# Will this change to a Trainium2 kernel pass its check?

The kernel runs 3 model parts in a row (ast, sdxl, stablelm) on the 8 cores of one Trainium2 chip. It is written with Tile and Bass and kept as a source tree under src/, which a build step joins into one file. The check builds it, runs it in the instruction-level simulator with the race detector on, and compares the outputs with a reference. The source before the change passes.

## The change

~~~diff
--- a/src/ast/attention.py
+++ b/src/ast/attention.py
@@ -1,4 +1,4 @@
-from src.ast import config as cfg, mlp
+from src.ast import config as cfg, mlp, weights
 from src.common import heads, products, qkv, rows
 from src.common.banks import Banks
 from src.common.follow import Follow
@@ -20,11 +20,13 @@
             here = slice(at, at + size)
             ahead.added(at, size, s.do("dve", env.nc.vector.tensor_copy, x[:, here], env.tile("a.xin")[:, here]))
         ahead.end()
+        weights.pick(s, 0)
         heads.prepare(s)
 def gather(env, i):
     Gathered(env, f"a{i}.1", cfg.COLS, cfg.GATHER_WAVES).send()
 def attend(env, i, cols):
-    source, weight = Gathered(env, f"a{i}.1", cfg.COLS, cfg.GATHER_WAVES), env.tile(f"a{i}.wqkv")
+    source = Gathered(env, f"a{i}.1", cfg.COLS, cfg.GATHER_WAVES)
+    weight = env.tile(f"a{i}.wqkv")[:].rearrange("p k j c -> p k (j c)")
     outs = [env.tile(f"a{i}.mu{u}") for u in range(3)]
     with Section(env, f"a{i}_attention") as s:
         banks = Banks(env)
--- a/src/ast/layer.py
+++ b/src/ast/layer.py
@@ -1,7 +1,8 @@
 from src.ast import attention, config as cfg, mlp, weights
 from src.common import consts, publish
+from src.common.follow import Also
 def loads(env):
-    parts = (("wqkv", weights.qkv), ("wof", weights.out), ("wup", weights.up), ("wdown", weights.down))
+    parts = (("wpair", weights.qkv), ("wof", weights.out), ("wup", weights.up), ("wdown", weights.down))
     return [(f"a{i}.{name}", lambda i=i, make=make: make(env, i)) for i in range(cfg.LAYERS) for name, make in parts]
 def stages(env, next_norm):
     cols = weights.Vectors(env)
@@ -9,7 +10,7 @@
         "setup": lambda: setup(env, cols),
         "a.vectors": lambda: cols.load(),
         "a.publish": lambda: publish.rows(env, env.outs[0], env.tile("y0")[:], env.tile("y0.all")[:]),
-        "a0.sum": lambda: mlp.add(env, 0, attention.follow(env, 1, cols)),
+        "a0.sum": lambda: mlp.add(env, 0, Also(attention.follow(env, 1, cols), lambda s: weights.pick(s, 1))),
         "a1.sum": lambda: mlp.add(env, 1, next_norm()),
     }
     for i in range(cfg.LAYERS):
--- a/src/ast/plan.py
+++ b/src/ast/plan.py
@@ -5,13 +5,14 @@
 from src.common.shapes import BF16, CORES, F32, HEAD, PART, SHARD
 FIRST_COLUMNS = cfg.LAYERS * 2 * cfg.COLS
 COLUMNS = cfg.LAYERS * (2 * cfg.COLS + 3 + cfg.HIDDEN)
-WAVES = (3, 2, 1)
+WAVES = (2, 2, 2)
 def layer(i):
     a = f"a{i}"
     before, early = (("setup", "setup"), ("a0.sum", "a0.mnorm"))[i]
     first, attn, mlp = (("setup", "a0.qkv", "a0.qkv"), ("a0.qkv", "a1.qkv", "a1.qkv"))[i]
     return [
-        Buffer(f"{a}.wqkv", [PART, cfg.COLS, 6 * HEAD], BF16, first, f"{a}.qkv"),
+        Buffer(f"{a}.wpair", [PART, cfg.COLS, 3, 3 * HEAD], BF16, first, before),
+        Buffer(f"{a}.wqkv", [PART, cfg.COLS, 3, 2 * HEAD], BF16, before, f"{a}.qkv"),
         Buffer(f"{a}.wof", [HEAD, CORES, cfg.WIDTH], BF16, attn, f"{a}.out"),
         Buffer(f"{a}.wos", [HEAD, CORES // 2, cfg.WIDTH], BF16, attn, f"{a}.out"),
         Buffer(f"{a}.wup", [PART, cfg.COLS, cfg.HIDDEN * PART], BF16, mlp, f"{a}.up"),
--- a/src/ast/weights.py
+++ b/src/ast/weights.py
@@ -6,13 +6,12 @@
 def split(env):
     return PairSplit(env, cfg.WHOLE * HEAD)
 def qkv(env, i):
-    pair, tile, loads = split(env), env.tile(f"a{i}.wqkv"), []
-    for j, name in enumerate("kqv"):
-        view = env.ins[f"ast_w_{name}"][i].rearrange("(k p) c -> p k c", p=PART)
-        at = 2 * j * HEAD
-        loads.append((tile[:, :, at : at + HEAD], pair.mine(view)))
-        loads.append((tile[:, :, at + HEAD : at + 2 * HEAD], pair.middle(view)))
-    return loads
+    tile = env.tile(f"a{i}.wpair")
+    return [(tile[:, :, j, :], env.ins[f"ast_w_{name}"][i].rearrange("(k p) c -> p k c", p=PART)) for j, name in enumerate("kqv")]
+def pick(s, i):
+    env, pair, raw, mine = s.env, split(s.env), s.env.tile(f"a{i}.wpair"), s.env.tile(f"a{i}.wqkv")
+    s.do("dve", env.nc.vector.tensor_copy, mine[:, :, :, :HEAD], pair.mine(raw[:]))
+    s.do("dve", env.nc.vector.tensor_copy, mine[:, :, :, HEAD:], pair.middle(raw[:]))
 def out(env, i):
     view = env.ins["ast_w_o"][i].rearrange("(j h e) c -> h e j c", h=3, e=HEAD)
     whole, middle = env.tile(f"a{i}.wof"), env.tile(f"a{i}.wos")
--- a/src/common/follow.py
+++ b/src/common/follow.py
@@ -24,6 +24,17 @@
             banks = BANKS[i % 2]
             places, tokens = self.norm.turn(self.normed, ks, banks, applied[i])
             self.norm.spread(ks, places, tokens, banks, self.columns, self.gain, self.bias, self.pick)
+class Also:
+    def __init__(self, follow, work):
+        self.follow, self.work = follow, work
+    def begin(self, s, banks):
+        self.s = s
+        self.follow.begin(s, banks)
+    def added(self, at, size, token):
+        self.follow.added(at, size, token)
+    def end(self):
+        self.follow.end()
+        self.work(self.s)
 class FollowRounded(Follow):
     def __init__(self, env, x, y, *rest, **more):
         super().__init__(env, x, *rest, **more)
--- a/src/sdxl/plan.py
+++ b/src/sdxl/plan.py
@@ -38,7 +38,7 @@
         *memory(),
         *cross(),
         Buffer("s.x", [SHARD, cfg.WIDTH], F32, "s.norm", "s.sum"),
-        Buffer("s.wqkv", [PART, cfg.COLS, 3 * cfg.MINE], BF16, "a1.qkv", "s.qkv"),
+        Buffer("s.wqkv", [PART, cfg.COLS, 3 * cfg.MINE], BF16, "a1.up", "s.qkv"),
         Buffer("s.wof", [PART, CORES, cfg.WIDTH], BF16, "s.qkv", "s.out"),
         Buffer("s.wos", [HEAD, CORES // 2, cfg.WIDTH], BF16, "s.qkv", "s.out"),
         Buffer("s.wgate", [PART, cfg.COLS, cfg.HIDDEN * PART], BF16, "s.out", "s.up"),
~~~

## Review

The change moves the pair selection of the query, key and value weights from the load into two vector copies. This look lists the files of the source tree.

~~~text
$ wc -l src/*
     1 src/NAME
    63 src/ast/attention.py
    22 src/ast/config.py
    25 src/ast/layer.py
    33 src/ast/mlp.py
    40 src/ast/plan.py
    46 src/ast/weights.py
   206 src/build.py
    64 src/common/arena.py
    19 src/common/banks.py
    35 src/common/columns.py
    24 src/common/consts.py
    14 src/common/env.py
    44 src/common/exchange.py
    53 src/common/follow.py
    30 src/common/gathered.py
    42 src/common/heads.py
    20 src/common/matmul.py
    42 src/common/mlp.py
    46 src/common/norm.py
    28 src/common/products.py
     4 src/common/project.py
     9 src/common/publish.py
    34 src/common/qkv.py
    22 src/common/rows.py
    70 src/common/section.py
    18 src/common/shapes.py
    54 src/common/shares.py
    32 src/common/softmax.py
    18 src/common/stream.py
   100 src/common/units.py
    47 src/main.py
    16 src/schedule.py
    54 src/sdxl/attention.py
    22 src/sdxl/config.py
    84 src/sdxl/cross.py
    33 src/sdxl/layer.py
    29 src/sdxl/memory.py
    33 src/sdxl/mlp.py
    58 src/sdxl/plan.py
    36 src/sdxl/weights.py
    56 src/stablelm/attention.py
    88 src/stablelm/causal.py
    16 src/stablelm/config.py
    15 src/stablelm/layer.py
    40 src/stablelm/plan.py
    62 src/stablelm/project.py
    48 src/stablelm/rotary.py
    19 src/stablelm/weights.py
  2014 total
~~~

The change gives new buffer lifetimes in src/ast/plan.py, in buffer lines that end in two stage names. This look reads the arena: how are addresses assigned?

~~~text
$ cat -n src/common/arena.py | sed -n '1,64p'
1	from src.common.shapes import F32
2	ALIGN = 64
3	class Buffer:
4	    def __init__(self, name, shape, dtype, first, last):
5	        self.name, self.shape, self.dtype = name, shape, dtype
6	        self.first, self.last = first, last
7	        size = 4 if dtype == F32 else 2
8	        for n in shape[1:]:
9	            size *= n
10	        self.bytes = -(-size // ALIGN) * ALIGN
11	        self.offset = None
12	def place(buffers, stages):
13	    number = {s: i for i, s in enumerate(stages)}
14	    spans = {b.name: (number[b.first], number[b.last]) for b in buffers}
15	    length = {name: hi - lo for name, (lo, hi) in spans.items()}
16	    orders = (
17	        lambda b: (-length[b.name], -b.bytes),
18	        lambda b: (-b.bytes, -length[b.name]),
19	        lambda b: -b.bytes * (length[b.name] + 1),
20	        lambda b: (length[b.name] < len(stages) // 2, -b.bytes),
21	        lambda b: (length[b.name] < len(stages) // 2, spans[b.name][0], -b.bytes),
22	        lambda b: (length[b.name] < len(stages) // 4, -b.bytes, spans[b.name][0]),
23	    )
24	    key = min(orders, key=lambda key: fit(sorted(buffers, key=key), spans))
25	    return fit(sorted(buffers, key=key), spans)
26	def fit(ordered, spans):
27	    done, top = [], 0
28	    for b in ordered:
29	        lo, hi = spans[b.name]
30	        busy = sorted((o.offset, o.offset + o.bytes) for o in done if spans[o.name][0] <= hi and lo <= spans[o.name][1])
31	        at = 0
32	        for start, end in busy:
33	            if at + b.bytes <= start:
34	                break
35	            at = max(at, end)
36	        b.offset = at
37	        done.append(b)
38	        top = max(top, at + b.bytes)
39	    return top
40	class Arena:
41	    def __init__(self, tc, stack, buffers, stages, limit):
42	        used = place(buffers, stages)
43	        assert used <= limit, f"SBUF plan takes {used} of {limit} bytes per partition"
44	        self.used, self.buffers, self.live = used, {b.name: b for b in buffers}, {}
45	        assert len(self.buffers) == len(buffers)
46	        self.by_tensor, self.turn = {}, dict.fromkeys(GROUPS, 0)
47	        self.pool = stack.enter_context(tc.sbuf_pool(name="arena", bufs=1))
48	        self.psum_pool = stack.enter_context(tc.psum_pool(name="banks", bufs=1))
49	    def known(self, tile):
50	        self.by_tensor[tile[:].tensor.name] = tile
51	        return tile
52	    def tile(self, name):
53	        if name not in self.live:
54	            b = self.buffers[name]
55	            self.live[name] = self.known(self.pool.tile(b.shape, b.dtype, name=name.replace(".", "_"), offset=b.offset))
56	        return self.live[name]
57	    def banks(self, first, shape, dtype=F32):
58	        return self.known(self.psum_pool.tile(shape, dtype, name=f"bank{first}", offset=first * BANK_BYTES))
59	    def psum(self, group, shape, dtype=F32):
60	        firsts = GROUPS[group]
61	        self.turn[group] += 1
62	        return self.banks(firsts[self.turn[group] % len(firsts)], shape, dtype)
63	BANK_BYTES = 2048
64	GROUPS = {"wide": (0, 2), "one": (4, 5, 6, 7)}
~~~

The new pick in weights.py uses PairSplit.mine and PairSplit.middle on a tile, where the old code used them on an input view. This look reads heads.py: where do those methods take their offset from?

~~~text
$ cat -n src/common/heads.py | sed -n '1,42p'
1	from concourse import bass
2	from src.common.arena import Buffer
3	from src.common.shapes import BF16, CORES, HEAD, PART, SHARD, TOKENS
4	SLOTS = 4
5	HALF = SHARD // 2
6	UNIT = CORES * HALF
7	UNITS = 5
8	SCALE = 0.125
9	LOW, HIGH = slice(0, HEAD), slice(HEAD, PART)
10	def buffers(first, last):
11	    return [
12	        Buffer("q", [PART, UNITS, UNIT], BF16, first, last),
13	        Buffer("k", [PART, SLOTS, TOKENS], BF16, first, last),
14	        Buffer("v", [PART, TOKENS // PART, SLOTS, PART], BF16, first, last),
15	        *(Buffer(f"vt{i}", [PART, TOKENS], BF16, first, last) for i in (0, 1)),
16	    ]
17	def prepare(s):
18	    tile, memset = s.env.tile, s.env.nc.vector.memset
19	    zero = s.do("dve", memset, tile("k")[HEAD:], 0.0)
20	    s.do("dve", memset, tile("k")[HEAD : HEAD + 1], 1.0, needs=(zero,))
21	    s.do("dve", memset, tile("q")[HEAD:], 0.0)
22	    s.do("dve", memset, tile("v")[:, :, :, HEAD:], 1.0)
23	def clear_maxima(env):
24	    env.nc.vector.memset(env.tile("q")[HEAD : HEAD + 1], 0.0)
25	class PairSplit:
26	    def __init__(self, env, whole):
27	        self.env, self.whole = env, whole
28	    def mine(self, view):
29	        at = self.env.odd * (self.whole + HEAD)
30	        return view[..., bass.ds(at, self.whole)]
31	    def middle(self, view):
32	        return view[..., self.whole : self.whole + HEAD]
33	def turn_values(env, vt, slots, cuts):
34	    rows = vt.shape[0]
35	    turned = env.arena.psum("one", [PART, len(cuts), rows], BF16)
36	    for b, (at, size) in enumerate(cuts):
37	        env.nc.tensor.transpose(turned[:size, b, :], vt[:, at : at + size], env.tile("ident")[:rows, :rows])
38	    whole = sum(size == cuts[0][1] for _, size in cuts)
39	    for parts, part in ((cuts[0][1], slice(0, whole)), (cuts[-1][1], slice(whole, len(cuts)))):
40	        if part.start < part.stop:
41	            src = turned[:parts, part, :].rearrange("p b (n e) -> p b n e", e=HEAD)
42	            env.nc.vector.tensor_copy(env.tile("v")[:parts, part, slots, :HEAD], src)
~~~

The new pick calls s.do on the vector engine inside a Section. This look reads section.py: how does a Section track dependencies, and what happens at its start and end?

~~~text
$ cat -n src/common/section.py | sed -n '1,70p'
1	ENGINES = ("pe", "act", "dve", "pool")
2	class Token:
3	    def __init__(self, engine, value):
4	        self.engine, self.value = engine, value
5	class Semaphores:
6	    def __init__(self, env, sets=2):
7	        self.sets = [{e: env.tc.alloc_semaphore(f"section{i}_{e}") for e in ENGINES} for i in range(sets)]
8	        self.turn = 0
9	    def take(self):
10	        self.turn += 1
11	        return self.sets[self.turn % len(self.sets)]
12	class Section:
13	    def __init__(self, env, name):
14	        self.env, self.name, self.sems = env, name, env.semaphores.take()
15	        nc = env.nc
16	        self.queues = {"pe": nc.tensor, "act": nc.scalar, "dve": nc.vector, "pool": nc.gpsimd}
17	        self.count, self.seen, self.tiles = dict.fromkeys(ENGINES, 0), {}, {}
18	        self.last = {e: {} for e in ENGINES}
19	        self.open = {e: set() for e in ENGINES}
20	    def __enter__(self):
21	        self.done = {}
22	        self.body = self.env.tc.tile_critical(name=self.name, done=self.done)
23	        self.body.__enter__()
24	        return self
25	    def __exit__(self, *error):
26	        assert error[0] or not any(self.open.values()), f"{self.name}: the last matmul does not count"
27	        for engine in ENGINES:
28	            for name, value in self.last[engine].items():
29	                self.done.setdefault((self.sems[engine], value), []).append(self.tiles[name][:])
30	            if self.count[engine]:
31	                self.done.setdefault((self.sems[engine], self.count[engine]), [])
32	        return self.body.__exit__(*error)
33	    def need(self, engine, *tokens):
34	        for token in tokens:
35	            if token is not None and self.seen.get((engine, token.engine), 0) < token.value:
36	                self.queues[engine].wait_ge(self.sems[token.engine], token.value)
37	                self.seen[engine, token.engine] = token.value
38	    def touch(self, engine, aps):
39	        for ap in aps:
40	            name = getattr(getattr(ap, "tensor", None), "name", None)
41	            if name in self.env.arena.by_tensor:
42	                self.tiles[name] = self.env.arena.by_tensor[name]
43	                self.open[engine].add(name)
44	    def mark(self, engine, instruction):
45	        instruction.then_inc(self.sems[engine], 1)
46	        self.count[engine] += 1
47	        for name in self.open[engine]:
48	            self.last[engine][name] = self.count[engine]
49	        self.open[engine].clear()
50	        return Token(engine, self.count[engine])
51	    def do(self, engine, call, *args, needs=(), **kwargs):
52	        if engine == "pool" and self.count[engine]:
53	            needs = (*needs, Token(engine, self.count[engine]))
54	        self.need(engine, *needs)
55	        self.touch(engine, (*args, *kwargs.values()))
56	        return self.mark(engine, call(*args, **kwargs))
57	    def matmul(self, out, lhs, rhs, start=True, stop=True, needs=(), mark=False):
58	        self.need("pe", *needs)
59	        self.touch("pe", (out, lhs, rhs))
60	        instruction = self.env.nc.tensor.matmul(out, lhsT=lhs, rhs=rhs, start=start, stop=stop)
61	        return self.mark("pe", instruction) if mark else None
62	    def accumulate(self, out, pairs, needs=(), start=True, stop=True, mark=True):
63	        last, token = len(pairs) - 1, None
64	        for i, (lhs, rhs) in enumerate(pairs):
65	            token = self.matmul(out, lhs, rhs, start and i == 0, stop and i == last, needs if i == 0 else (), mark and i == last)
66	        return token
67	    def warm(self, out, count, needs=()):
68	        zeros = self.env.tile("zeros")
69	        for i in range(count):
70	            self.matmul(out, zeros[:, : out.shape[0]], zeros[:, : out.shape[1]], needs=needs, mark=i == count - 1)
~~~

The stage names in the buffers need an order, and the stage order decides which load runs where. This look reads schedule.py: what is the sequence of stages, and how are the loads placed among them?

~~~text
$ cat -n src/schedule.py | sed -n '1,16p'
1	STAGES = (
2	    ["setup", "a0.norm", "a.vectors", "a0.qkv", "a0.attn", "s.vectors", "l.vectors", "a0.out", "a0.mnorm", "a0.up", "a0.down", "s.columns", "a0.sum"]
3	    + ["a1.norm", "s.memory", "a1.qkv", "a1.attn", "a1.out", "a1.mnorm", "a1.up", "a1.down", "a1.sum"]
4	    + ["s.norm", "s.heads", "l.tables", "s.qkv", "s.attn", "s.out", "a.publish", "s.cross", "s.cout", "s.mnorm", "s.up", "s.down", "s.sum"]
5	    + ["l.norm", "s.publish", "l.qkv", "l.attn", "l.out", "l.end"]
6	)
7	FIRST, LAST = STAGES[0], STAGES[-1]
8	def run(env, work, loads):
9	    assert set(work) == set(STAGES), set(work) ^ set(STAGES)
10	    for stage in STAGES:
11	        before = env.stream.signals
12	        with env.nc.named_scope(stage):
13	            work[stage]()
14	            for name, make in loads:
15	                if env.arena.buffers[name].first == stage:
16	                    env.stream.load(name.replace(".", "_"), make(), env.stream.signals if env.stream.signals > before else 0)
~~~

The attention file calls the new pick within a Section and hands a rearranged weight view on. This look reads the file before the change: where do the added copies stand?

~~~text
$ cat -n src/ast/attention.py | sed -n '1,63p'
1	from src.ast import config as cfg, mlp
2	from src.common import heads, products, qkv, rows
3	from src.common.banks import Banks
4	from src.common.follow import Follow
5	from src.common.gathered import Gathered
6	from src.common.heads import HIGH, LOW
7	from src.common.products import Job
8	from src.common.section import Section
9	from src.common.shapes import CORES, PART, even_pieces
10	from src.common.units import Attention, Unit
11	def follow(env, i, cols):
12	    columns = Gathered(env, f"a{i}.1", cfg.COLS, cfg.GATHER_WAVES)
13	    at = i * cfg.COLS
14	    return Follow(env, env.tile("a.x")[:], env.tile(f"a{i}.n1")[:], "work0", cfg.EPS, columns.mine, columns.size, lambda k: cols.col("g_a", at + k), lambda k: cols.col("b_a", at + k))
15	def first(env, cols):
16	    ahead, x = follow(env, 0, cols), env.tile("a.x")
17	    with Section(env, "a0_norm") as s:
18	        ahead.begin(s, Banks(env))
19	        for at, size in even_pieces(cfg.WIDTH, 512):
20	            here = slice(at, at + size)
21	            ahead.added(at, size, s.do("dve", env.nc.vector.tensor_copy, x[:, here], env.tile("a.xin")[:, here]))
22	        ahead.end()
23	        heads.prepare(s)
24	def gather(env, i):
25	    Gathered(env, f"a{i}.1", cfg.COLS, cfg.GATHER_WAVES).send()
26	def attend(env, i, cols):
27	    source, weight = Gathered(env, f"a{i}.1", cfg.COLS, cfg.GATHER_WAVES), env.tile(f"a{i}.wqkv")
28	    outs = [env.tile(f"a{i}.mu{u}") for u in range(3)]
29	    with Section(env, f"a{i}_attention") as s:
30	        banks = Banks(env)
31	        s.warm(banks.flat(3), cfg.WARM[i])
32	        made, columns = {}, [slice(j * PART, (j + 1) * PART) for j in range(3)]
33	        jobs = [Job(weight, columns[j], bank, lambda token, j=j: made.update({j: token})) for j, bank in enumerate((4, 6, 2))]
34	        products.run(s, banks, source.group, jobs, source.rounds(), begun=env.stream.signal)
35	        if i == 0:
36	            turned = cols.rest.turn_in(s, banks.flat(0))
37	            banks.release(0, 1, turned)
38	            s.need("act", turned)
39	            s.need("dve", turned)
40	        keys = [qkv.key(s, banks, 4, part, slot, made[0], cols.col("b_k", i, part)) for slot, part in enumerate((LOW, HIGH))]
41	        queries = [qkv.query(s, banks, 6, part, unit, half, made[1], cols.col("b_q", i, part)) for unit, part, half in ((0, LOW, 0), (1, LOW, 1), (2, HIGH, None))]
42	        banks.release(4, 2, *keys)
43	        banks.release(6, 2, *queries)
44	        units = [Unit(u, slot, outs[u], (queries[u],), (keys[slot],), ()) for u, slot in enumerate((0, 0, 1))]
45	        work = Attention(s, banks, units)
46	        work.ahead(0, 0)
47	        ready = qkv.value(s, banks, 2, PART, slice(0, 2), made[2], env.tile("vt0"), (6, 7), cols.col("b_v", i), lambda: work.ahead(0, 1))
48	        work.ahead(0, 2)
49	        for unit in units:
50	            unit.ready_v = ready
51	        work.run()
52	def send(env, i):
53	    outs = [env.tile(f"a{i}.mu{u}") for u in range(3)]
54	    whole, middle = env.tile(f"a{i}.mf"), env.tile(f"a{i}.ms")
55	    env.exchange.swap([[(whole[:, :, h, :], outs[h][:]) for h in (0, 1)], [(middle[:], outs[2][:])]])
56	def out(env, i, cols):
57	    heads.clear_maxima(env)
58	    whole = env.tile(f"a{i}.mf")[:].rearrange("e r h t -> e r (h t)")
59	    middle = env.tile(f"a{i}.ms")[:].rearrange("e (j h) t -> e j (h t)", h=2)
60	    wof, wos = env.tile(f"a{i}.wof"), env.tile(f"a{i}.wos")
61	    early = [(whole[:, r, :], wof[:, r, :]) for r in range(CORES)]
62	    late = [(middle[:, j, :], wos[:, j, :]) for j in range(CORES // 2)]
63	    rows.project(env, f"a{i}_out", env.tile("a.x")[:], early, late, env.tile("a.bo")[:, i, :], mlp.follow(env, i, cols), warm=(cfg.WARM_OUT, cfg.WARM_NORM))
~~~

schedule.py lines 13 to 16 run the stage work first and issue its loads after it; section.py shows do adds no wait on a load itself. This look reads layer.py: does the setup stage call attention.first, so that pick would precede the load of a0.wpair?

~~~text
$ cat -n src/ast/layer.py | sed -n '1,25p'
1	from src.ast import attention, config as cfg, mlp, weights
2	from src.common import consts, publish
3	def loads(env):
4	    parts = (("wqkv", weights.qkv), ("wof", weights.out), ("wup", weights.up), ("wdown", weights.down))
5	    return [(f"a{i}.{name}", lambda i=i, make=make: make(env, i)) for i in range(cfg.LAYERS) for name, make in parts]
6	def stages(env, next_norm):
7	    cols = weights.Vectors(env)
8	    work = {
9	        "setup": lambda: setup(env, cols),
10	        "a.vectors": lambda: cols.load(),
11	        "a.publish": lambda: publish.rows(env, env.outs[0], env.tile("y0")[:], env.tile("y0.all")[:]),
12	        "a0.sum": lambda: mlp.add(env, 0, attention.follow(env, 1, cols)),
13	        "a1.sum": lambda: mlp.add(env, 1, next_norm()),
14	    }
15	    for i in range(cfg.LAYERS):
16	        for name, stage in (("qkv", attention.attend), ("out", attention.out), ("up", mlp.forward)):
17	            work[f"a{i}.{name}"] = lambda i=i, stage=stage: stage(env, i, cols)
18	        for name, stage in (("norm", attention.gather), ("attn", attention.send), ("mnorm", mlp.gather), ("down", mlp.send)):
19	            work[f"a{i}.{name}"] = lambda i=i, stage=stage: stage(env, i)
20	    return work
21	def setup(env, cols):
22	    env.nc.sync.dma_start(out=env.tile("a.xin")[:], in_=env.ins["ast_x"][:, :])
23	    consts.load(env)
24	    cols.load_first()
25	    attention.first(env, cols)
~~~

layer.py line 25 puts attention.first inside setup, and schedule.py lines 13 to 16 issue the a0.wpair load afterwards; a late load is now a hazard. If pick runs before the load in program order, the reaction of the build or the simulator matters. This look greps the library: which lines treat a read of a tile that was not written before it?

~~~text
$ grep -rnE '[Uu]ninit|unwritten|never written|not written|before (it is |being |any )?writ|no writer|without a write|read-before|never been written' lib/concourse
(library or docs, not printed)
~~~

The library grep showed an uninitialised-read switch, default on, in bass_interp_rust.pyi lines 453 to 465. The pages in docs describe Tile's treatment of tiles. This look greps them: what do they say of a read of a tile with no earlier write, at the build or in the simulator?

~~~text
$ grep -rnE '[Uu]ninit|unwritten|never written|not written|before (it is |being |any )?writ|no writer|stale|NaN|tile_critical' docs
(library or docs, not printed)
~~~

The docs grep pointed to 02-tile.md lines 118 to 140 on critical sections and the done argument. This look reads them: on what does a section with done wait before its body, and is a read of a tile with no write treated?

~~~text
$ cat -n docs/trainium-docs/programming-models/02-tile.md | sed -n '114,175p'
(library or docs, not printed)
~~~

For a section with done=, 02-tile.md line 153 has Tile hold each body instruction back behind prior work that touches its tensors. A dynamic vector read may be a hazard too: heads.py line 29 takes the offset of mine from env.odd. This look reads qkv.py, which attention.py imports: which engine reads a dynamic slice there?

~~~text
$ cat -n src/common/qkv.py | sed -n '1,34p'
1	from src.common.gathered import GROUP
2	from src.common.heads import HALF, SCALE
3	from src.common.products import pair, wide
4	from src.common.shapes import ACT, ALU, HEAD, PART, SHARD, TOKENS
5	def key(s, banks, bank, rows, slot, made, bias=None):
6	    out = wide(s.env.tile("k")[:HEAD, slot, :])
7	    return evacuate(s, out, pair(banks, bank, rows), bias, made)
8	def evacuate(s, out, src, bias, *needs):
9	    if bias is None:
10	        return s.do("act", s.env.nc.scalar.copy, out, src, needs=needs)
11	    return s.do("act", s.env.nc.scalar.activation, out, src, ACT.Identity, bias=bias, needs=needs)
12	def query(s, banks, bank, rows, unit, half, made, bias=None):
13	    env = s.env
14	    out = env.tile("q")[:HEAD, unit, :].rearrange("p (g r t) -> p g r t", r=GROUP, t=HALF)
15	    src = pair(banks, bank, rows).rearrange("p g (r t) -> p g r t", t=SHARD)
16	    src = env.columns(src, env.odd * HALF, HALF) if half is None else src[..., half * HALF : (half + 1) * HALF]
17	    if bias is None:
18	        return s.do("dve", env.nc.vector.tensor_scalar_mul, out, src, SCALE, needs=(made,))
19	    return s.do("dve", env.nc.vector.tensor_scalar, out=out, in0=src, scalar1=bias, scalar2=SCALE, op0=ALU.add, op1=ALU.mult, needs=(made,))
20	def value(s, banks, bank, rows, slots, made, vt, spare, bias=None, between=lambda: None):
21	    env, half = s.env, TOKENS // PART // 2
22	    flat = evacuate(s, wide(vt[:rows, :]), pair(banks, bank, slice(0, rows)), bias, made)
23	    banks.release(bank, 2, flat)
24	    between()
25	    tokens = []
26	    for i, bank in enumerate(spare):
27	        out = banks.flat(bank)[:, : half * rows].rearrange("p (b n) -> p b n", n=rows)
28	        for b in range(half):
29	            at = (i * half + b) * PART
30	            turned = s.matmul(out[:, b, :], vt[:rows, at : at + PART], env.tile("ident")[:rows, :rows], needs=(flat, *banks.needs(bank)), mark=b == half - 1)
31	        dst = env.tile("v")[:, i * half : (i + 1) * half, slots, :HEAD]
32	        tokens.append(s.do("act", env.nc.scalar.copy, dst, out.rearrange("p b (n e) -> p b n e", e=HEAD), needs=(turned,)))
33	        banks.release(bank, 1, tokens[-1])
34	    return tokens
~~~

The library grep pointed to bass_interp_rust.pyi lines 453 to 465 for the read check. This look reads them: what exactly does the simulator treat as an error when a tile holds unwritten bytes or those of another tensor?

~~~text
$ cat -n lib/concourse/bass_interp_rust.pyi | sed -n '440,475p'
(library or docs, not printed)
~~~

bass_interp_rust.pyi lines 461 to 463 say that, with the check at its default, a read of unwritten bytes raises. The order in layer.py and schedule.py puts pick ahead of the a0.wpair load.

## Verdict

1. The change loads raw weights into wpair and lets two vector copies in pick fill wqkv.
2. Before, the load wrote a0.wqkv at the end of stage setup, and attend read it in stage a0.qkv, later in schedule.py lines 2 to 6.
3. Now pick(s, 0) stands in attention.first, which layer.py line 25 calls inside setup. schedule.py lines 13 to 16 run the stage's work first and then issue its loads. The copies therefore precede the a0.wpair load in program order. For a section with done=, 02-tile.md line 153 orders each body instruction behind prior work that touches its tensors; this load is later work. Section.do adds no wait on a load either. The copies read unwritten bytes, which the simulator rejects by default (bass_interp_rust.pyi lines 461 to 463).
4. Layer 1 is ordered: its load belongs to a0.qkv, its pick to a0.sum.
5. Dynamic slice on the vector engine: qkv.py lines 16 to 19 use env.odd there already; closed.
6. Shared bytes: wpair and wqkv overlap in their stage, so arena.py line 30 keeps them apart; closed.
7. Open: the arena total, the s.wqkv load's go count, and whether Tile blocks a read ahead of a first write, perhaps as a deadlock. The bad read weighs most.

Forecast: bad read.

## The check

~~~text
tile_stack_ast_sdxl_stablelm.py: 46 modules, 1865 lines
E   concourse.bass_interp.WorkerFailure: Worker process crashed during simulation: 1 (exit code 1), 2 (exit code 1), 3 (exit code 1), 4 (exit code 1), 5 (exit code 1), 6 (exit code 1), 7 (exit code 1), 8 (exit code 1)
E   Worker 1 raised RuntimeError: Attempt to read data for sbuf tensor a0_wpair_183 (id: 24) accessed memory that's uninitialized [len(self.mem_ids) = 217]
E   caused by RuntimeError: in instruction I-185: OpDebugInfo(OpDebugInfoData { op_name: None, tensorizer_id: None, filename: Some("tile_stack_ast_sdxl_stablelm.py"), lineno: Some(143), bass_funcname: Some("common_section__Section.do"), kernel_name: Some("test_tile_stack_ast_sdxl_stablelm:timed_kernel/setup"), 
E   (The other workers' errors are in this exception's `raised`, and on stderr.)
1 failed
~~~

## Finding the cause

The check raised an uninitialized read of a0_wpair in stage setup at Section.do, so the question whether Tile blocks such a read is settled: no build stop. The cure issues that load before attention.first. This look reads products.py: do its jobs accept the rearranged weight view of attend?

~~~text
$ cat -n src/common/products.py | sed -n '1,28p'
1	import itertools
2	from src.common.gathered import GROUP
3	from src.common.shapes import SHARD
4	PIECE = GROUP * SHARD
5	class Job:
6	    def __init__(self, weight, cols, bank, done):
7	        self.weight, self.cols, self.bank, self.done = weight, cols, bank, done
8	        self.rows = cols.stop - cols.start
9	def run(s, banks, moving, jobs, rounds, ready=lambda k: (), beside=iter(()), begun=None):
10	    for part in rounds:
11	        last = part is rounds[-1]
12	        for job in jobs:
13	            for i in (0, 1):
14	                out = banks.flat(job.bank + i)[: job.rows, :PIECE]
15	                for k in part:
16	                    begin, end = part is rounds[0] and k == part[0], last and k == part[-1]
17	                    needs = (*ready(k), *(banks.needs(job.bank + i) if begin else ()))
18	                    made = s.matmul(out, job.weight[:, k, job.cols], moving(k, i), begin, end, needs, end and i == 1)
19	                    if begun and last:
20	                        begun = begun()
21	                for other in itertools.islice(beside, 1):
22	                    other()
23	            if last:
24	                job.done(made)
25	def pair(banks, bank, rows):
26	    return banks.view(bank, 2)[rows, :, :PIECE]
27	def wide(ap):
28	    return ap.rearrange("p (i n) -> p i n", n=PIECE)
~~~

The down projection in common/mlp.py fills the parts whose sizes WAVES sets to (2, 2, 2). This look reads that file: does any line depend on the wave sizes?

~~~text
$ cat -n src/common/mlp.py | sed -n '1,42p'
1	from src.common import products
2	from src.common.products import Job, pair, wide
3	from src.common.shapes import ACT, ALU, PART, SHARD
4	PAIRS = (0, 2, 4, 6)
5	class Hidden:
6	    def __init__(self, s, banks, tile):
7	        self.s, self.env, self.banks, self.tile, self.ready = s, s.env, banks, tile, {}
8	    def block(self, m):
9	        return wide(self.tile[:, m, :])
10	    def gelu(self, m, bank, bias):
11	        def done(made):
12	            token = self.s.do("act", self.env.nc.scalar.activation, self.block(m), pair(self.banks, bank, slice(0, PART)), ACT.Gelu_apprx_tanh, bias=bias, needs=(made,))
13	            self.ready[m] = (token,)
14	            self.banks.release(bank, 2, token)
15	        return done
16	    def gate(self, m, bank, bias):
17	        def done(made):
18	            here, nc = self.block(m), self.env.nc
19	            needs = (made, *self.ready[m])
20	            token = self.s.do("dve", nc.vector.scalar_tensor_tensor, out=here, in0=pair(self.banks, bank, slice(0, PART)), scalar=bias, in1=here, op0=ALU.add, op1=ALU.mult, needs=needs)
21	            self.ready[m] = (token,)
22	            self.banks.release(bank, 2, token)
23	        return done
24	def up(s, banks, source, depth, jobs):
25	    for first in range(0, len(jobs), len(PAIRS)):
26	        rounds = [range(depth)] if first else source.rounds()
27	        products.run(s, banks, source.group, jobs[first : first + len(PAIRS)], rounds, begun=None if first else s.env.stream.signal)
28	def down(s, banks, hidden, weight, depth, shares, turn):
29	    env = s.env
30	    env.nc.scalar.preload_act_table_set(SOFTMAX_TABLE)
31	    def moving(k, i):
32	        return hidden.tile[:, k, i * products.PIECE : (i + 1) * products.PIECE]
33	    for c in range(sum(shares.waves)):
34	        bank = PAIRS[(turn + c) % len(PAIRS)]
35	        dst = shares.part(c).rearrange("p (i s) t -> p i s t", i=2)
36	        def done(made, bank=bank, dst=dst, c=c):
37	            src = pair(banks, bank, slice(0, PART)).rearrange("p i (s t) -> p i s t", t=SHARD)
38	            engine, copy = (("dve", env.nc.vector.tensor_copy), ("act", env.nc.scalar.copy))[c % 2]
39	            token = s.do(engine, copy, dst, src, needs=(made,))
40	            banks.release(bank, 2, token)
41	        products.run(s, banks, moving, [Job(weight, slice(c * PART, (c + 1) * PART), bank, done)], [range(depth)], lambda k: hidden.ready[k])
42	SOFTMAX_TABLE = "natural_log_exp_and_others"
~~~

The load list in layer.py carries wpair for both layers, and the cure would take the first one out. This look greps src: which lines name wpair, wqkv and stream.load?

~~~text
$ grep -rnE 'wpair|wqkv|stream\.load|stream\.signal' src
src/sdxl/layer.py:6:        ("s.wqkv", lambda: weights.qkv(env)),
src/sdxl/plan.py:41:        Buffer("s.wqkv", [PART, cfg.COLS, 3 * cfg.MINE], BF16, "a1.up", "s.qkv"),
src/sdxl/attention.py:18:    source, weight = Gathered(env, "s.1", cfg.COLS, cfg.GATHER_WAVES), env.tile("s.wqkv")
src/sdxl/attention.py:26:        products.run(s, banks, source.group, [job(0, 4), job(1, 6), job(2, 2)], source.rounds(), begun=env.stream.signal)
src/sdxl/weights.py:15:    tile = env.tile("s.wqkv")
src/sdxl/weights.py:36:        env.stream.load("s_vectors", self.loads + rows, env.stream.signals)
src/schedule.py:11:        before = env.stream.signals
src/schedule.py:16:                    env.stream.load(name.replace(".", "_"), make(), env.stream.signals if env.stream.signals > before else 0)
src/common/mlp.py:27:        products.run(s, banks, source.group, jobs[first : first + len(PAIRS)], rounds, begun=None if first else s.env.stream.signal)
src/common/rows.py:19:                env.stream.signal()
src/ast/layer.py:5:    parts = (("wpair", weights.qkv), ("wof", weights.out), ("wup", weights.up), ("wdown", weights.down))
src/ast/plan.py:14:        Buffer(f"{a}.wpair", [PART, cfg.COLS, 3, 3 * HEAD], BF16, first, before),
src/ast/plan.py:15:        Buffer(f"{a}.wqkv", [PART, cfg.COLS, 3, 2 * HEAD], BF16, before, f"{a}.qkv"),
src/ast/attention.py:29:    weight = env.tile(f"a{i}.wqkv")[:].rearrange("p k j c -> p k (j c)")
src/ast/attention.py:36:        products.run(s, banks, source.group, jobs, source.rounds(), begun=env.stream.signal)
src/ast/weights.py:9:    tile = env.tile(f"a{i}.wpair")
src/ast/weights.py:12:    env, pair, raw, mine = s.env, split(s.env), s.env.tile(f"a{i}.wpair"), s.env.tile(f"a{i}.wqkv")
src/ast/weights.py:42:        env.stream.load("a_vectors", self.rest.loads + rows, 0)
src/stablelm/layer.py:3:    return [("l.wqkv", lambda: weights.qkv(env)), ("l.wo", lambda: weights.out(env))]
src/stablelm/project.py:29:        at, weight = "kqv".index(kind) * cfg.MINE + j * PART, self.env.tile("l.wqkv")
src/stablelm/plan.py:31:        Buffer("l.wqkv", [PART, cfg.COLS, 3 * cfg.MINE], BF16, "s.up", "l.qkv"),
src/stablelm/weights.py:7:    tile = env.tile("l.wqkv")
src/stablelm/weights.py:18:        env.stream.load("l_vectors", self.loads + rotary.sources(env), env.stream.signals)
~~~

The moved load would follow consts.load and cols.load_first on the sync queue. This look reads consts.py: does anything in it occupy the sync queue?

~~~text
$ cat -n src/common/consts.py | sed -n '1,24p'
1	import numpy as np
2	from src.common.arena import Buffer
3	from src.common.shapes import BF16, F32, PART
4	EPS = {"eps5": 1e-5, "eps6": 1e-6}
5	NEVER = -1e30
6	def buffers(first, last):
7	    return [
8	        Buffer("ident", [PART, PART], BF16, first, last),
9	        Buffer("ident_raw", [PART, PART], F32, first, first),
10	        Buffer("ones", [PART, PART], BF16, first, last),
11	        Buffer("zeros", [PART, 512], BF16, first, last),
12	        Buffer("eps5", [PART, 1], F32, first, last),
13	        Buffer("eps6", [PART, 1], F32, first, last),
14	    ]
15	def load(env):
16	    nc = env.nc
17	    raw, ident = env.tile("ident_raw"), env.tile("ident")
18	    table = nc.inline_tensor(np.eye(PART, dtype=np.float32), name="ident_table")
19	    nc.sync.dma_start(out=raw[:], in_=table[:, :])
20	    nc.vector.tensor_copy(ident[:], raw[:])
21	    nc.vector.memset(env.tile("ones")[:], 1.0)
22	    nc.vector.memset(env.tile("zeros")[:], 0.0)
23	    for name, value in EPS.items():
24	        nc.vector.memset(env.tile(name)[:], value)
~~~

The printed error names a0_wpair and stage setup. This look greps the whole check.log for other failures: do all workers report the same tile, or is another tensor named as well?

~~~text
$ grep -rnE 'uninitialized|RuntimeError|conflict|Race' check.log
23:RuntimeError: in instruction I-185: OpDebugInfo(OpDebugInfoData { op_name: None, tensorizer_id: None, filename: Some("tile_stack_ast_sdxl_stablelm.py"), lineno: Some(143), bass_funcname: Some("common_section__Section.do"), kernel_name: Some("test_tile_stack_ast_sdxl_stablelm:timed_
39:RuntimeError: Attempt to read data for sbuf tensor a0_wpair_183 (id: 24) accessed memory that's uninitialized [len(self.mem_ids) = 217]
41:RuntimeError: in instruction I-185: OpDebugInfo(OpDebugInfoData { op_name: None, tensorizer_id: None, filename: Some("tile_stack_ast_sdxl_stablelm.py"), lineno: Some(143), bass_funcname: Some("common_section__Section.do"), kernel_name: Some("test_tile_stack_ast_sdxl_stablelm:timed_
57:RuntimeError: Attempt to read data for sbuf tensor a0_wpair_183 (id: 24) accessed memory that's uninitialized [len(self.mem_ids) = 217]
59:RuntimeError: in instruction I-185: OpDebugInfo(OpDebugInfoData { op_name: None, tensorizer_id: None, filename: Some("tile_stack_ast_sdxl_stablelm.py"), lineno: Some(143), bass_funcname: Some("common_section__Section.do"), kernel_name: Some("test_tile_stack_ast_sdxl_stablelm:timed_
75:RuntimeError: Attempt to read data for sbuf tensor a0_wpair_183 (id: 24) accessed memory that's uninitialized [len(self.mem_ids) = 217]
77:RuntimeError: in instruction I-185: OpDebugInfo(OpDebugInfoData { op_name: None, tensorizer_id: None, filename: Some("tile_stack_ast_sdxl_stablelm.py"), lineno: Some(143), bass_funcname: Some("common_section__Section.do"), kernel_name: Some("test_tile_stack_ast_sdxl_stablelm:timed_
93:RuntimeError: Attempt to read data for sbuf tensor a0_wpair_183 (id: 24) accessed memory that's uninitialized [len(self.mem_ids) = 217]
95:RuntimeError: in instruction I-185: OpDebugInfo(OpDebugInfoData { op_name: None, tensorizer_id: None, filename: Some("tile_stack_ast_sdxl_stablelm.py"), lineno: Some(143), bass_funcname: Some("common_section__Section.do"), kernel_name: Some("test_tile_stack_ast_sdxl_stablelm:timed_
111:RuntimeError: Attempt to read data for sbuf tensor a0_wpair_183 (id: 24) accessed memory that's uninitialized [len(self.mem_ids) = 217]
113:RuntimeError: in instruction I-185: OpDebugInfo(OpDebugInfoData { op_name: None, tensorizer_id: None, filename: Some("tile_stack_ast_sdxl_stablelm.py"), lineno: Some(143), bass_funcname: Some("common_section__Section.do"), kernel_name: Some("test_tile_stack_ast_sdxl_stablelm:timed
129:RuntimeError: Attempt to read data for sbuf tensor a0_wpair_183 (id: 24) accessed memory that's uninitialized [len(self.mem_ids) = 217]
[cut]
~~~

Each error line shown from check.log names a0_wpair or Section.do; products.py line 18 indexes the weight view by block and columns, and common/mlp.py line 33 takes the sum of the waves. Line 16 of schedule.py still issues the load after setup. Does placing that load before attention.first let the check pass?

The message names an uninitialized read of a0_wpair in stage setup, from Section.do. The added line weights.pick(s, 0) in attention.first brings it about: layer.py calls attention.first inside setup, while schedule.py lines 13 to 16 issue the a0.wpair load only after the stage's work. In program order the two vector copies come first and the load second, so Tile has no earlier write for the copies to wait on (02-tile.md line 153). Before the change the a0.wqkv load also stood after setup, but its reader, attend, stood three stages later. Layer 1 has its load in a0.qkv and its pick in a0.sum, so it has the right order.

~~~diff
--- a/src/ast/layer.py
+++ b/src/ast/layer.py
@@ -3,7 +3,7 @@
 from src.common.follow import Also
 def loads(env):
     parts = (("wpair", weights.qkv), ("wof", weights.out), ("wup", weights.up), ("wdown", weights.down))
-    return [(f"a{i}.{name}", lambda i=i, make=make: make(env, i)) for i in range(cfg.LAYERS) for name, make in parts]
+    return [(f"a{i}.{name}", lambda i=i, make=make: make(env, i)) for i in range(cfg.LAYERS) for name, make in parts if (i, name) != (0, "wpair")]
 def stages(env, next_norm):
     cols = weights.Vectors(env)
     work = {
@@ -23,5 +23,6 @@
     env.nc.sync.dma_start(out=env.tile("a.xin")[:], in_=env.ins["ast_x"][:, :])
     consts.load(env)
     cols.load_first()
+    env.stream.load("a0_wpair", weights.qkv(env, 0), 0)
     attention.first(env, cols)
 
~~~

The load of a0.wpair now precedes the section a0_norm in program order, so Tile adds the wait of the first copy on the load's semaphore. The uninitialized read should be gone, and the check should likely pass with outputs equal to the reference within its tolerance.

~~~text
tile_stack_ast_sdxl_stablelm.py: 46 modules, 1866 lines
Relative error of output 0 in the simulator: 3.863e-03
Relative error of output 1 in the simulator: 4.690e-03
Relative error of output 2 in the simulator: 4.702e-03
1 passed
~~~

The fix was run again with one part left out at a time (lines of the changed kernel):
- src/ast/layer.py:6: not needed, the check passes without it.
- src/ast/layer.py:26: needed, the last part left.

What is left of the fix, which passes:

~~~diff
--- a/src/ast/layer.py
+++ b/src/ast/layer.py
@@ -23,5 +23,6 @@
     env.nc.sync.dma_start(out=env.tile("a.xin")[:], in_=env.ins["ast_x"][:, :])
     consts.load(env)
     cols.load_first()
+    env.stream.load("a0_wpair", weights.qkv(env, 0), 0)
     attention.first(env, cols)
 
~~~

## Why

The change adds weights.pick(s, 0) to attention.first, which layer.py calls inside setup, while schedule.py issues the a0.wpair load only after that stage's work. The two vector copies therefore precede the tile's first load in program order, and the check stopped on an uninitialized read of a0_wpair in setup, at Section.do. With one stream.load of a0.wpair added ahead of attention.first, the check passed; the rerun showed that the patch's filter in loads was not needed, so the reduced version, which also passes, issues the later load too.

To carry away: in these runs a copy placed ahead of the first write of the tile it reads failed, while weight reads with a write of their tile ahead of them in program order held.

Read before the verdict: src/common/arena.py:1-64, src/common/heads.py:1-42, src/common/section.py:1-70, src/schedule.py:1-16, src/ast/attention.py:1-63, src/ast/layer.py:1-25, docs/trainium-docs/programming-models/02-tile.md:114-175, src/common/qkv.py:1-34, lib/concourse/bass_interp_rust.pyi:440-475.
